# Will this change to a Trainium2 kernel pass its check?

The kernel runs 3 model parts in a row (gemma270, modernb, openelm) on the 8 cores of one Trainium2 chip. It is written with Tile and Bass and kept as a source tree under src/, which a build step joins into one file. The check builds it, runs it in the instruction-level simulator with the race detector on, and compares the outputs with a reference. The source before the change passes.

## The change

~~~diff
--- a/src/common/stream.py
+++ b/src/common/stream.py
@@ -1,8 +1,15 @@
 from src.common.arena import BF16
-RING = 12
+RING, PIECE, WINDOW = 32, 5 * 1024, 3
+class Load:
+    def __init__(self, tensor, dst, src, span):
+        self.tensor, self.dst, self.src, self.span = tensor, dst, src, span
+    def pieces(self):
+        count = self.dst.shape[1]
+        step = max(1, PIECE * count // (self.span.stop - self.span.start))
+        return [slice(i, min(i + step, count)) for i in range(0, count, step)]
 class Stream:
     def __init__(self, k):
-        self.k, self.shelf, self.loads, self.sent, self.live = k, k.arena.shelf["ring"], [], 0, {}
+        self.k, self.shelf, self.loads, self.sent, self.piece, self.live = k, k.arena.shelf["ring"], [], 0, 0, {}
         self.sems = [k.tc.alloc_semaphore(f"stream{i}") for i in range(RING)]
     def plan(self, name, shape, src, rows=None, view=None):
         size = 2
@@ -12,24 +19,38 @@
             self.shelf.reopen()
         first = self.shelf.at
         tensor = self.shelf.put(name, shape, BF16)
-        self.loads.append((tensor, view(tensor[:]) if view else tensor[:rows], src, range(first, self.shelf.at)))
+        self.loads.append(Load(tensor, view(tensor[:]) if view else tensor[:rows], src, range(first, self.shelf.at)))
         return tensor
-    def send(self, most=None):
-        k = self.k
-        while self.sent < len(self.loads) and most != 0:
-            tensor, dst, src, span = self.loads[self.sent]
-            if any(span.start < other.stop and other.start < span.stop for other in self.live.values()):
+    def ready(self, most):
+        out = []
+        for load in self.loads[self.sent : self.sent + (most or len(self.loads))]:
+            if any(load.span.start < other.stop and other.start < load.span.stop for other in self.live.values()):
                 break
-            sem = self.sems[self.sent % RING]
-            with k.tc.tile_critical(name=f"stream{self.sent}", done={(sem, 16): [tensor[:]]}):
-                k.nc.sync.dma_start(dst, src).then_inc(sem, 16)
-            self.live[tensor.name] = span
-            self.sent += 1
-            most = most and most - 1
-    def free(self, *tensors):
+            self.live[load.tensor.name] = load.span
+            out.append(load)
+        return out
+    def send(self, most=None, behind=()):
+        nc, loads, table, under_way = self.k.nc, self.ready(most), {}, []
+        if not loads:
+            return
+        with self.k.tc.tile_critical(name=f"stream{self.sent}", done=table):
+            if behind:
+                nc.sync.keepalive_nop([nc.sync.lower_ap(t[:]) for t in behind])
+            for load in loads:
+                for piece in load.pieces():
+                    if len(under_way) >= WINDOW:
+                        nc.sync.wait_ge(*under_way[-WINDOW])
+                    sem = self.sems[self.piece % RING]
+                    under_way.append((sem, 16 * sum(sem is other for other, _ in under_way) + 16))
+                    nc.sync.dma_start(load.dst[:, piece], load.src[:, piece]).then_inc(sem, 16)
+                    table[under_way[-1]] = [load.tensor[:]]
+                    self.piece += 1
+                self.sent += 1
+            table[under_way[-1]].extend(t[:] for t in behind)
+    def free(self, *tensors, behind=()):
         for tensor in tensors:
             del self.live[tensor.name]
-        self.send()
+        self.send(behind=behind)
 def packed(matrix, rows=128):
     return matrix.rearrange("(p c) n -> p c n", p=rows)
 def blocks(matrix, rows=128):
--- a/src/gemma/config.py
+++ b/src/gemma/config.py
@@ -7,7 +7,7 @@
         self.name, self.first, self.n = name, first, count
         self.tiles = range(first // 32, (first + count) // 32)
         self.keys = range(first // 16, (first + count) // 16)
-        self.half = HT // 4
+        self.turns = -(-HT * count // 512)
 A, B = Group("a", 0, 64), Group("b", 64, 96)
 GROUPS = (A, B)
 OWNER = [g for g in GROUPS for _ in g.keys]
@@ -19,8 +19,8 @@
 TURN = (4, 5)
 MIX = 6
 OUT = {A: (7, 6), B: (7, 6)}
-GATE = {A: (0, 1, 2, 3), B: (4, 5, 2, 3)}
-DOWN = {A: (0, 1), B: (6, 7)}
+GATE = {A: ((0, 2), (1, 3)), B: ((4, 5), (0, 2), (1, 3), (4, 5))}
+DOWN = {A: (6, 7), B: (0, 1)}
 def runs(b):
     tiles = list(range(2 * b + 2))
     return [tiles[i : i + 4] for i in range(0, len(tiles), 4)]
--- a/src/gemma/gate.py
+++ b/src/gemma/gate.py
@@ -4,26 +4,18 @@
 from src.gemma.config import CH, GATE, HT
 ACT = mybir.ActivationFunctionType
 ALU = mybir.AluOpType
-def project(k, l, t, w):
-    nc, n = k.nc, t.n
-    banks = [k.arena.bank[i] for i in GATE[t.g]]
-    with Section(k, f"g{l}_gate_{t.g.name}") as s:
-        made = []
-        for i in range(HT // 4):
-            gel, own = t.gel[i % 2], banks[2 * (i % 2) : 2 * (i % 2) + 2]
-            if i > 1:
-                s.wait(nc.tensor, made[i - 2])
-            for bank, wt in zip(own, (w.gate, w.up)):
-                for j in range(4):
-                    for ch in range(CH):
-                        mm = nc.tensor.matmul(wide(bank, [4, n])[:, j, :], wt[:, ch, 4 * i + j :: HT], t.h[:, ch, :], start=ch == 0, stop=ch == CH - 1)
-                if wt is w.gate:
-                    s.wait(nc.scalar, s.pe(mm))
-            upped = s.pe(mm)
-            if i > 1:
-                s.wait(nc.scalar, made[i - 2])
-            gelled = s.act(nc.scalar.activation(gel[:], wide(own[0], [4, n]), ACT.Gelu_apprx_tanh))
-            s.wait(nc.vector, upped, gelled)
-            made.append(s.dve(nc.vector.tensor_tensor(t.hid[:, 4 * i : 4 * i + 4, :], gel[:], wide(own[1], [4, n]), ALU.mult)))
-        s.ends(pe=[w.gate, w.up, t.h, *banks], act=[banks[0], banks[2], *t.gel], dve=[banks[1], banks[3], *t.gel, t.hid])
+def project(k, l, t, w, i):
+    nc, n, gel, tiles = k.nc, t.n, t.gel[i % 2], HT // t.g.turns
+    bg, bu = (k.arena.bank[j] for j in GATE[t.g][i])
+    with Section(k, f"g{l}_gate_{t.g.name}{i}") as s:
+        for bank, wt in ((bg, w.gate), (bu, w.up)):
+            for j in range(tiles):
+                for ch in range(CH):
+                    mm = nc.tensor.matmul(wide(bank, [tiles, n])[:, j, :], wt[:, ch, tiles * i + j :: HT], t.h[:, ch, :], start=ch == 0, stop=ch == CH - 1)
+            if wt is w.gate:
+                s.wait(nc.scalar, s.pe(mm))
+        gelled = s.act(nc.scalar.activation(gel[:], wide(bg, [tiles, n]), ACT.Gelu_apprx_tanh))
+        s.wait(nc.vector, s.pe(mm), gelled)
+        s.dve(nc.vector.tensor_tensor(t.hid[:, tiles * i : tiles * i + tiles, :], gel[:], wide(bu, [tiles, n]), ALU.mult))
+        s.ends(pe=[w.gate, w.up, t.h, bg, bu], act=[bg, gel], dve=[bu, gel, t.hid])
 
--- a/src/gemma/plan.py
+++ b/src/gemma/plan.py
@@ -31,7 +31,7 @@
         self.qt = work("g_qt" + s, [P, HALVES, HEADS, n])
         self.qu = work("g_qu" + s, [P, HALVES, HEADS, n])
         end, k.arena.shelf["work"].at = k.arena.shelf["work"].at, back
-        self.gel = [work(f"g_gel{i}" + s, [P, 4, n]) for i in range(2)]
+        self.gel = [work(f"g_gel{i}" + s, [P, HT // g.turns, n]) for i in range(2)]
         self.hid = work("g_hid" + s, [P, HT, n])
         assert k.arena.shelf["work"].at <= end
         k.arena.shelf["work"].at = end
--- a/src/gemma/query.py
+++ b/src/gemma/query.py
@@ -19,20 +19,18 @@
             s.wait(nc.scalar, asked)
             gained = s.act(nc.scalar.activation(t.qg[:, e], pq, ACT.Copy, scale=pl.qnorm.cols[:, e, l : l + 1]))
             s.act(nc.scalar.activation(t.qsq[:, e].rearrange("p b h a -> p h b a"), pq.rearrange("p h (b a) -> p h b a", a=32), ACT.Square))
-            s.wait(nc.gpsimd, gained)
-            cosed = s.pool(nc.gpsimd.tensor_tensor(t.qt[:, e], t.qg[:, e], t.cos[:].unsqueeze(1).broadcast_to([128, HEADS, n]), ALU.mult))
-        s.wait(nc.vector, gained)
+            s.wait(nc.vector, gained)
+            s.dve(nc.vector.tensor_tensor(t.qt[:, e], t.qg[:, e], t.cos[:].unsqueeze(1).broadcast_to([128, HEADS, n]), ALU.mult))
         for e in range(HALVES):
             turned = s.dve(nc.vector.tensor_tensor(t.qu[:, e], t.qg[:, 1 - e], t.sin[:, e, :].unsqueeze(1).broadcast_to([128, HEADS, n]), ALU.mult))
-        s.wait(nc.vector, turned, cosed)
+        s.wait(nc.vector, turned)
         for e in range(HALVES):
             split = [a[:, e].rearrange("p h (b a) -> p h b a", a=32) for a in (t.qt, t.qu)]
             s.dve(nc.vector.tensor_tensor(t.q[:, e].rearrange("p b h a -> p h b a"), *split, ALU.add))
         s.ends(
             pe=[w.q, t.h, *banks],
             act=[*banks, t.qg, t.qsq, pl.qnorm.cols],
-            pool=[t.qg, t.cos, t.qt],
-            dve=[t.qg, t.sin, t.qt, t.qu, t.q],
+            dve=[t.qg, t.cos, t.sin, t.qt, t.qu, t.q],
         )
 def roots(k, l, t):
     nc, c, n, bank = k.nc, k.c, t.n, k.arena.bank[ROWS[t.g]]
--- a/src/schedule.py
+++ b/src/schedule.py
@@ -1,3 +1,4 @@
+from functools import partial
 from src.common import consts, exchange, gains, matrices
 from src.common.arena import BF16, Arena
 from src.common.order import Lanes
@@ -31,11 +32,10 @@
     pid = nc.sync.partition_id()
     for g in GROUPS:
         load.rows(k, pl.tok[g], pid)
-    k.stream.send(2)
+    k.stream.send(3)
     load.small(k, pid)
     for g in GROUPS:
         load.turns(k, pl.tok[g], pid)
-    k.stream.send()
     consts.build(k)
     nc.scalar.preload_act_table_set("natural_log_exp_and_others")
     for g in GROUPS:
@@ -51,7 +51,6 @@
 def gemma(k, l):
     nc, pl, w = k.nc, k.g, k.gw[l]
     a, b = (pl.tok[g] for g in GROUPS)
-    last = l == 1
     for t in (a, b):
         kv.project(k, l, t, w)
         exchange.gather(
@@ -60,29 +59,34 @@
             (pl.vals[t.g][:], t.vs[:], "R (c p) f -> S (R p) c f", {"p": 16}),
         )
         query.project(k, l, t, w)
+    for t in (a, b):
         query.roots(k, l, t)
-    k.stream.free(w.k, w.v, w.q)
-    for t in (a, b):
-        for i in t.g.tiles:
-            attn.score(k, l, t, i)
-            attn.turn(k, l, t, i)
-            attn.mix(k, l, t, i)
-    for t in (a, b):
-        proj.out(k, l, t, w)
-        norm.post(k, f"g{l}_out", t, OUT[t.g], pl.norm[2 + l])
-        norm.pre(k, f"g{l}_out", t, OUT[t.g][1], pl.norm[4 + l])
+    k.stream.free(w.k, w.v, w.q, behind=[pl.keys[B], pl.vals[B]])
+    score, turn, mix = ({i: partial(f, k, l, t, i) for t in (a, b) for i in t.g.tiles} for f in (attn.score, attn.turn, attn.mix))
+    score[0](), score[1](), turn[0](), score[2](), mix[0](), turn[1](), mix[1]()
+    proj.out(k, l, a, w)
+    score[3](), turn[2]()
+    norm.post(k, f"g{l}_out", a, OUT[A], pl.norm[2 + l])
+    mix[2](), score[4](), turn[3]()
+    norm.pre(k, f"g{l}_out", a, OUT[A][0], pl.norm[4 + l])
+    mix[3](), turn[4](), mix[4]()
+    proj.out(k, l, b, w)
     k.stream.free(w.o)
+    norm.post(k, f"g{l}_out", b, OUT[B], pl.norm[2 + l])
+    norm.pre(k, f"g{l}_out", b, OUT[B][1], pl.norm[4 + l])
     nc.scalar.preload_act_table_set("gelu_apprx_tanh_and_others")
     for t in (a, b):
-        gate.project(k, l, t, w)
+        for i in range(t.g.turns):
+            gate.project(k, l, t, w, i)
     k.stream.free(w.gate, w.up)
     nc.scalar.preload_act_table_set("natural_log_exp_and_others")
     for t in (a, b):
         proj.down(k, l, t, w)
+    k.stream.free(w.down)
+    for t in (a, b):
         norm.post(k, f"g{l}_down", t, DOWN[t.g], pl.norm[6 + l])
-        if not last:
+        if l == 0:
             norm.pre(k, f"g{l}_down", t, DOWN[t.g][1], pl.norm[1])
-    k.stream.free(w.down)
 def modernb(k):
     nc, pl, w = k.nc, k.m, k.mw
     a, b = (k.g.tok[g] for g in GROUPS)
~~~

## Review

The change rewrites src/common/stream.py around pieces, a window of waits and one critical per send, and it reshapes gel. What shapes do the weight loads and the shared work tiles have in the plan?

~~~text
$ cat -n src/gemma/plan.py | sed -n '1,75p'
1	from src.common.arena import F32, P
2	from src.common.gains import Gains
3	from src.common.stream import couples, packed
4	from src.gemma.config import CH, D, GROUPS, HALVES, HEADS, HT
5	class Tokens:
6	    def __init__(self, k, g):
7	        work, n, s = k.arena.shelf["work"].put, g.n, "_" + g.name
8	        self.g, self.n = g, n
9	        self.rows = work("g_rows" + s, [n, D])
10	        self.turns = work("g_turns" + s, [n, 2, P])
11	        self.x = work("g_x" + s, [P, CH, n], F32)
12	        self.sq = work("g_sq" + s, [P, CH, n])
13	        self.rs = work("g_rs" + s, [P, n], F32)
14	        self.y = work("g_y" + s, [P, CH, n], F32)
15	        self.h = work("g_h" + s, [P, CH, n])
16	        self.cos = work("g_cos" + s, [P, n])
17	        self.sin = work("g_sin" + s, [P, 2, n])
18	        self.kg = work("g_kg" + s, [P, HALVES, n])
19	        self.ksq = work("g_ksq" + s, [P, HALVES, n])
20	        self.kt = work("g_kt" + s, [P, HALVES, n], F32)
21	        self.ku = work("g_ku" + s, [P, HALVES, n], F32)
22	        self.rk = work("g_rk" + s, [P, n], F32)
23	        self.ks = work("g_ks" + s, [P, HALVES, n])
24	        self.vs = work("g_vs" + s, [n, 256])
25	        self.q = work("g_q" + s, [P, HALVES, n // 32, HEADS, 32])
26	        self.rq = work("g_rq" + s, [P, n // 32], F32)
27	        self.mix = work("g_mix" + s, [P, HALVES, HEADS, n])
28	        back = k.arena.shelf["work"].at
29	        self.qg = work("g_qg" + s, [P, HALVES, HEADS, n])
30	        self.qsq = work("g_qsq" + s, [P, HALVES, n // 32, HEADS, 32])
31	        self.qt = work("g_qt" + s, [P, HALVES, HEADS, n])
32	        self.qu = work("g_qu" + s, [P, HALVES, HEADS, n])
33	        end, k.arena.shelf["work"].at = k.arena.shelf["work"].at, back
34	        self.gel = [work(f"g_gel{i}" + s, [P, 4, n]) for i in range(2)]
35	        self.hid = work("g_hid" + s, [P, HT, n])
36	        assert k.arena.shelf["work"].at <= end
37	        k.arena.shelf["work"].at = end
38	class Plan:
39	    def __init__(self, k):
40	        work, wire, const = (k.arena.shelf[n].put for n in ("work", "wire", "const"))
41	        self.tok = {g: Tokens(k, g) for g in GROUPS}
42	        self.p = [work(f"g_p{i}", [P, 1280]) for i in range(2)]
43	        self.pt = [work(f"g_pt{i}", [P, 10, P]) for i in range(2)]
44	        self.diag = [work(f"g_diag{i}", [P, P]) for i in range(2)]
45	        self.stat = [work(f"g_stat{i}", [P, 16], F32) for i in range(2)]
46	        self.keys = {g: wire(f"g_keys_{g.name}", [P, 8, HALVES, g.n]) for g in GROUPS}
47	        self.vals = {g: wire(f"g_vals_{g.name}", [P, g.n // 16, 256]) for g in GROUPS}
48	        self.causal = const("g_causal", [P, 256])
49	        self.places = const("g_places", [P, 257], F32)
50	        self.norm = Gains(k, "g_norm", ["gemma270_g_" + n for n in ("a", "a2", "m", "m2")], D, True, 1.0, D**0.5)
51	        self.qnorm = Gains(k, "g_qnorm", ["gemma270_g_qn"], 256, False, 0.0, 16.0 * 0.0625)
52	        self.knorm = Gains(k, "g_knorm", ["gemma270_g_kn"], 256, False, 0.0, 16.0)
53	class Weights:
54	    def __init__(self, k, layer):
55	        def plan(name, rows, cols, split=packed, view=None):
56	            return k.stream.plan(f"g{layer}_{name}", [P, rows // P, cols], split(k.ins["gemma270_w_" + name][layer, :, :]), view=view)
57	        self.k, self.v, self.q = plan("k", D, 256), plan("v", D, 256), plan("q", D, 1024)
58	        self.o = plan("o", 1024, D, couples, lambda t: t.rearrange("p (h e) n -> p h e n", e=2))
59	        self.gate, self.up, self.down = plan("gate", D, 2048), plan("up", D, 2048), plan("down", 2048, D)
~~~

The plan shows gate and up with 2048 columns, and g_gel and g_hid placed from the offset of g_qg on, with an assert that they end no later than g_qu. What values do HT, the half count and the bank tables have in the config, which decides whether the new turns cover every hidden tile?

~~~text
$ cat -n src/gemma/config.py | sed -n '1,50p'
1	D, CH = 640, 5
2	HEADS, HALVES = 4, 2
3	HT = 16
4	EPS = 1e-6
5	class Group:
6	    def __init__(self, name, first, count):
7	        self.name, self.first, self.n = name, first, count
8	        self.tiles = range(first // 32, (first + count) // 32)
9	        self.keys = range(first // 16, (first + count) // 16)
10	        self.half = HT // 4
11	A, B = Group("a", 0, 64), Group("b", 64, 96)
12	GROUPS = (A, B)
13	OWNER = [g for g in GROUPS for _ in g.keys]
14	ENTER = {A: (0, 1, 2), B: (3, 4, 5)}
15	KV = {A: (0, 1, 2), B: (5, 6, 7)}
16	QUERY = {A: (3, 4), B: (0, 1)}
17	ROWS = {A: 2, B: 7}
18	SCORE = {0: (0,), 1: (1,), 2: (2, 3), 3: (0, 1), 4: (2, 3, 0)}
19	TURN = (4, 5)
20	MIX = 6
21	OUT = {A: (7, 6), B: (7, 6)}
22	GATE = {A: (0, 1, 2, 3), B: (4, 5, 2, 3)}
23	DOWN = {A: (0, 1), B: (6, 7)}
24	def runs(b):
25	    tiles = list(range(2 * b + 2))
26	    return [tiles[i : i + 4] for i in range(0, len(tiles), 4)]
~~~

HT is 16, so for B (count 96) turns is 16*96/512 = 3 and tiles is 16//3 = 5, which covers 15 of 16 hidden tiles, although GATE[B] lists four pairs. Hazards: (1) hidden tile 15 of B; (2) stream semaphores, window and queue; (3) gather behind the stream; (4) bank sharing in the new order; (5) GpSimd cosine moved; (6) OUT, DOWN banks. Does proj.down read all 16 tiles?

~~~text
$ cat -n src/gemma/proj.py | sed -n '1,50p'
1	from concourse import mybir
2	from src.common.arena import wide
3	from src.common.order import Section
4	from src.gemma.config import CH, DOWN, HALVES, HEADS, HT, OUT
5	ACT = mybir.ActivationFunctionType
6	def out(k, l, t, w):
7	    pairs = [(w.o[:, 2 * h + e, :], t.mix[:, e, h, :]) for h in range(HEADS) for e in range(HALVES)]
8	    project(k, f"g{l}_out_{t.g.name}", t, OUT[t.g], pairs, [w.o, t.mix])
9	def down(k, l, t, w):
10	    project(k, f"g{l}_down_{t.g.name}", t, DOWN[t.g], [(w.down[:, i, :], t.hid[:, i, :]) for i in range(HT)], [w.down, t.hid])
11	def project(k, name, t, banks, pairs, read):
12	    nc, n, bank = k.nc, t.n, k.arena.bank[banks[0]]
13	    with Section(k, name) as s:
14	        y = wide(bank, [CH, n])
15	        for m in range(CH):
16	            for i, (wt, act) in enumerate(pairs):
17	                mm = nc.tensor.matmul(y[:, m, :], wt[:, m::CH], act, start=i == 0, stop=i == len(pairs) - 1)
18	        s.wait(nc.scalar, s.pe(mm))
19	        s.act(nc.scalar.activation(t.sq[:], y, ACT.Square))
20	        s.ends(pe=[*read, bank], act=[bank, t.sq])
~~~

Lines 9 and 10 of proj.py read t.hid[:, i, :] for i in range(HT), so hidden tile 15 of B is read while no turn of the new gate writes it. How does the arena place overlapping tiles, and does it release an older tile when a later one takes its bytes?

~~~text
$ cat -n src/common/arena.py | sed -n '1,80p'
1	from concourse import mybir
2	F32, BF16 = mybir.dt.float32, mybir.dt.bfloat16
3	WIDTH = {F32: 4, BF16: 2}
4	P = 128
5	MAP = {
6	    "const": (0, 7 * 1024),
7	    "wire": (7 * 1024, 13 * 1024),
8	    "work": (20 * 1024, 50 * 1024),
9	    "side": (70 * 1024, 17 * 1024),
10	    "cache": (87 * 1024, 10 * 1024),
11	    "ring": (97 * 1024, 110 * 1024),
12	}
13	class Shelf:
14	    def __init__(self, arena, name):
15	        self.arena, self.name = arena, name
16	        first, size = MAP[name]
17	        self.first, self.at, self.end = arena.base + first, arena.base + first, arena.base + first + size
18	    def reopen(self):
19	        self.at = self.first
20	    def put(self, name, shape, dtype=BF16):
21	        size = WIDTH[dtype]
22	        for n in shape[1:]:
23	            size *= n
24	        here = self.at
25	        self.at = here + (size + 31) // 32 * 32
26	        assert self.at <= self.end, f"shelf {self.name} is full at {name}: {self.at - self.end} bytes over"
27	        return self.arena.at(name, shape, dtype, here)
28	class Arena:
29	    def __init__(self, nc):
30	        self.nc = nc
31	        total = max(first + size for first, size in MAP.values())
32	        self.base = (nc.sbuf_base + 63) // 64 * 64
33	        nc.alloc_sbuf_tensor("slab", [P, self.base - nc.sbuf_base + total], mybir.dt.uint8)
34	        self.shelf = {name: Shelf(self, name) for name in MAP}
35	        self.bank = [nc.alloc_psum_tensor(f"bank{i}", [P, 512], F32) for i in range(8)]
36	    def at(self, name, shape, dtype, offset):
37	        return self.nc.alloc_sbuf_tensor_at(name, list(shape), dtype, offset=offset)
38	def wide(bank, dims):
39	    return cut(bank[:], dims)
40	def half(bank, dims):
41	    return cut(bank[:].bitcast(BF16), dims)
42	def cut(ap, dims):
43	    size = 1
44	    for n in dims:
45	        size *= n
46	    ap = ap[:, :size]
47	    if len(dims) == 1:
48	        return ap
49	    names = "abcde"[: len(dims)]
50	    return ap.rearrange(f"p ({' '.join(names)}) -> p {' '.join(names)}", **dict(zip(names, dims)))
~~~

Shelf.put lines show only placement by offset with no release of an older tile. For the stream, where do the pages in docs explain tile_critical and done?

~~~text
$ grep -rnE 'done=|done table|tile_critical' docs
(library or docs, not printed)
~~~

The grep pointed to docs/trainium-docs/programming-models/02-tile.md, lines 118 to 160, for sections with done. What do these lines require of values within one section and of waits?

~~~text
$ cat -n docs/trainium-docs/programming-models/02-tile.md | sed -n '116,172p'
(library or docs, not printed)
~~~

For a section with done=, that page counts the listed values from the section's entry (line 147). The order inside one body is left to the kernel, so inside one send the rotation rests on the window's own waits. Which of g_p, g_pt, g_diag, g_stat and the banks do score, turn and mix read and write?

~~~text
$ cat -n src/gemma/attn.py | sed -n '1,80p'
1	from concourse import mybir
2	from src.common.arena import wide
3	from src.common.order import Section
4	from src.gemma.config import HALVES, HEADS, MIX, OWNER, SCORE, TURN, runs
5	ACT = mybir.ActivationFunctionType
6	ALU = mybir.AluOpType
7	AX = mybir.AxisListType
8	def score(k, l, t, b):
9	    nc, pl, c, own = k.nc, k.g, k.c, b - t.g.tiles[0]
10	    keys, p, stat = pl.keys, pl.p[b % 2], pl.stat[b % 2]
11	    banks = [k.arena.bank[i] for i in SCORE[b]]
12	    rq, top, floor = t.rq[:, own : own + 1], stat[:, 3:4], stat[:, 4:5]
13	    with Section(k, f"g{l}_score{b}") as s:
14	        for i, run in enumerate(runs(b)):
15	            g, out, last = OWNER[run[0]], wide(banks[i], [128 * len(run)]), run[-1] == 2 * b + 1
16	            lo = 16 * (run[0] - g.keys[0])
17	            for e in range(HALVES):
18	                kk = keys[g][:, :, e, lo : lo + 16 * len(run)].rearrange("p r (c a) -> p c r a", a=16)
19	                mm = nc.tensor.matmul(out, t.q[:, e, own].rearrange("p h a -> p (h a)"), kk, start=e == 0, stop=e == 1)
20	                if last and e == 0:
21	                    nc.tensor.matmul(out[:, 128 * len(run) - 256 :], c.ident(), pl.causal[:], start=False, stop=False)
22	            scored = s.pe(mm)
23	            s.wait(nc.vector, scored)
24	            topped = s.dve(nc.vector.tensor_reduce(stat[:, i : i + 1], out, AX.X, ALU.max))
25	        s.wait(nc.vector, topped)
26	        if len(banks) > 1:
27	            topped = s.dve(nc.vector.tensor_reduce(top, stat[:, : len(banks)], AX.X, ALU.max))
28	            s.wait(nc.vector, topped)
29	        floored = s.dve(nc.vector.scalar_tensor_tensor(floor, top if len(banks) > 1 else stat[:, 0:1], -1.0, rq, ALU.mult, ALU.mult))
30	        s.wait(nc.scalar, floored)
31	        for i, run in enumerate(runs(b)):
32	            out = wide(banks[i], [128 * len(run)])
33	            s.act(nc.scalar.activation(p[:, 128 * run[0] : 128 * run[-1] + 128], out, ACT.Exp, bias=floor, scale=rq, accum_out=stat[:, 5 + i : 6 + i]))
34	        seen = [keys[g] for g in dict.fromkeys(OWNER[run[0]] for run in runs(b))]
35	        s.ends(pe=[t.q, *seen, c.eye, pl.causal, *banks], dve=[*banks, stat, t.rq], act=[*banks, p, stat, t.rq])
36	def turn(k, l, t, b):
37	    nc, pl, c = k.nc, k.g, k.c
38	    p, pt, diag, stat = (a[b % 2] for a in (pl.p, pl.pt, pl.diag, pl.stat))
39	    banks = [k.arena.bank[i] for i in TURN]
40	    with Section(k, f"g{l}_turn{b}") as s:
41	        n = len(runs(b))
42	        total, inv = stat[:, 8:9], stat[:, 9:10]
43	        if n > 1:
44	            s.wait(nc.vector, s.dve(nc.vector.tensor_reduce(total, stat[:, 5 : 5 + n], AX.X, ALU.add)))
45	        s.wait(nc.vector, s.dve(nc.vector.reciprocal(inv, total if n > 1 else stat[:, 5:6])))
46	        s.wait(nc.tensor, s.dve(nc.vector.tensor_scalar(diag[:], c.ident(), inv, None, ALU.mult)))
47	        copied = []
48	        for i, run in enumerate(runs(b)):
49	            out = wide(banks[i % 2], [len(run), 128])
50	            if i > 1:
51	                s.wait(nc.tensor, copied[i - 2])
52	            for j, kt in enumerate(run):
53	                mm = nc.tensor.matmul(out[:, j, :], p[:, 128 * kt : 128 * kt + 128], diag[:], start=True, stop=True)
54	            turned = s.pe(mm)
55	            dst = pt[:, run[0] : run[-1] + 1, :]
56	            if i % 2:
57	                s.wait(nc.vector, turned)
58	                copied.append(s.dve(nc.vector.tensor_copy(dst, out)))
59	            else:
60	                s.wait(nc.scalar, turned)
61	                copied.append(s.act(nc.scalar.activation(dst, out, ACT.Copy)))
62	        s.ends(pe=[p, diag, *banks[:n]], dve=[stat, c.eye, diag, *([pt, banks[1]] if n > 1 else [])], act=[pt, banks[0]])
63	def mix(k, l, t, b):
64	    nc, pl, own = k.nc, k.g, b - t.g.tiles[0]
65	    vals, pt, bank = pl.vals, pl.pt[b % 2], k.arena.bank[MIX]
66	    with Section(k, f"g{l}_mix{b}") as s:
67	        out = wide(bank, [HALVES, HEADS, 32])
68	        for e in range(HALVES):
69	            for kt in range(2 * b + 2):
70	                v = vals[OWNER[kt]][:, kt - OWNER[kt].keys[0], e::2]
71	                mm = nc.tensor.matmul(out[:, e].rearrange("p h a -> p (h a)"), v, pt[:, kt, :], start=kt == 0, stop=kt == 2 * b + 1)
72	        s.wait(nc.vector, s.pe(mm))
73	        s.dve(nc.vector.tensor_copy(t.mix[:, :, :, 32 * own : 32 * own + 32], out))
74	        seen = [vals[g] for g in dict.fromkeys(OWNER[: 2 * b + 2])]
75	        s.ends(pe=[*seen, pt, bank], dve=[bank, t.mix])
~~~

In the new order each turn(i) precedes the next score of the same parity and each mix(i) precedes the next turn of that parity, and mix reads neither g_stat nor g_p, so g_p, g_pt, g_stat and g_diag hold. MIX is bank 6. Which banks do norm.post and norm.pre use, and does anything stay in a bank between them?

~~~text
$ cat -n src/gemma/norm.py | sed -n '1,60p'
1	from concourse import mybir
2	from src.common import norms
3	from src.common.arena import wide
4	from src.common.order import Section
5	from src.gemma.config import CH, D, EPS
6	ALU = mybir.AluOpType
7	def post(k, name, t, banks, gain):
8	    nc, n, c = k.nc, t.n, k.c
9	    by, bs = (k.arena.bank[i] for i in banks)
10	    with Section(k, f"{name}_post_{t.g.name}") as s:
11	        y, total = wide(by, [CH, n]), wide(bs, [n])
12	        summed = norms.sums(k, s, total, t.sq)
13	        rooted = norms.root(k, s, t.rs[:], total, c.eps(D, EPS), summed)
14	        normed = norms.scaled(k, s, t.y, y, gain, t.rs[:], [rooted])
15	        s.wait(nc.vector, normed)
16	        s.dve(nc.vector.tensor_tensor(t.x[:], t.x[:], t.y[:], ALU.add))
17	        s.ends(pe=[t.sq, c.ones, bs], act=[bs, t.rs, c.epsilon], dve=[by, t.rs, t.y, t.x, k.g.norm.cols])
18	def pre(k, name, t, bank, gain):
19	    nc, n, c, bank = k.nc, t.n, k.c, k.arena.bank[bank]
20	    with Section(k, f"{name}_pre_{t.g.name}") as s:
21	        total = wide(bank, [n])
22	        summed = norms.squares(k, s, total, t.x[:], t.sq[:], [])
23	        rooted = norms.root(k, s, t.rs[:], total, c.eps(D, EPS), summed)
24	        norms.scaled(k, s, t.h, t.x[:], gain, t.rs[:], [rooted])
25	        s.ends(pe=[t.sq, c.ones, bank], act=[t.x, t.sq, bank, t.rs, c.epsilon], dve=[t.x, t.rs, t.h, k.g.norm.cols])
~~~

In the query file the cosine moves from GpSimd to the vector engine. Which accesses, waits and banks does query.py have in project and roots?

~~~text
$ cat -n src/gemma/query.py | sed -n '1,60p'
1	from concourse import mybir
2	from src.common import norms
3	from src.common.arena import wide
4	from src.common.order import Section
5	from src.gemma.config import CH, EPS, HALVES, HEADS, QUERY, ROWS
6	ACT = mybir.ActivationFunctionType
7	ALU = mybir.AluOpType
8	def project(k, l, t, w):
9	    nc, n, pl = k.nc, t.n, k.g
10	    banks = [k.arena.bank[i] for i in QUERY[t.g]]
11	    with Section(k, f"g{l}_query_{t.g.name}") as s:
12	        for e in range(HALVES):
13	            pq = wide(banks[e], [HEADS, n])
14	            for h in range(HEADS):
15	                at = 256 * h + 128 * e
16	                for ch in range(CH):
17	                    mm = nc.tensor.matmul(pq[:, h, :], w.q[:, ch, at : at + 128], t.h[:, ch, :], start=ch == 0, stop=ch == CH - 1)
18	            asked = s.pe(mm)
19	            s.wait(nc.scalar, asked)
20	            gained = s.act(nc.scalar.activation(t.qg[:, e], pq, ACT.Copy, scale=pl.qnorm.cols[:, e, l : l + 1]))
21	            s.act(nc.scalar.activation(t.qsq[:, e].rearrange("p b h a -> p h b a"), pq.rearrange("p h (b a) -> p h b a", a=32), ACT.Square))
22	            s.wait(nc.gpsimd, gained)
23	            cosed = s.pool(nc.gpsimd.tensor_tensor(t.qt[:, e], t.qg[:, e], t.cos[:].unsqueeze(1).broadcast_to([128, HEADS, n]), ALU.mult))
24	        s.wait(nc.vector, gained)
25	        for e in range(HALVES):
26	            turned = s.dve(nc.vector.tensor_tensor(t.qu[:, e], t.qg[:, 1 - e], t.sin[:, e, :].unsqueeze(1).broadcast_to([128, HEADS, n]), ALU.mult))
27	        s.wait(nc.vector, turned, cosed)
28	        for e in range(HALVES):
29	            split = [a[:, e].rearrange("p h (b a) -> p h b a", a=32) for a in (t.qt, t.qu)]
30	            s.dve(nc.vector.tensor_tensor(t.q[:, e].rearrange("p b h a -> p h b a"), *split, ALU.add))
31	        s.ends(
32	            pe=[w.q, t.h, *banks],
33	            act=[*banks, t.qg, t.qsq, pl.qnorm.cols],
34	            pool=[t.qg, t.cos, t.qt],
35	            dve=[t.qg, t.sin, t.qt, t.qu, t.q],
36	        )
37	def roots(k, l, t):
38	    nc, c, n, bank = k.nc, k.c, t.n, k.arena.bank[ROWS[t.g]]
39	    with Section(k, f"g{l}_roots_{t.g.name}") as s:
40	        rows = wide(bank, [n // 32])
41	        for b in range(n // 32):
42	            for e in range(HALVES):
43	                mm = nc.tensor.matmul(rows[:, b : b + 1], t.qsq[:, e, b].rearrange("p h a -> p (h a)"), c.ones[:, 0:1], start=e == 0, stop=e == 1)
44	        norms.root(k, s, t.rq[:], rows, c.eps(256, EPS), s.pe(mm))
45	        s.ends(pe=[t.qsq, c.ones, bank], act=[bank, t.rq, c.epsilon])
~~~

query.py shows qu and q on the vector engine behind the waits of lines 24 and 27, and the diff puts qt there too, behind a vector wait for gained. norm.post reads y from the bank that proj.project filled in an earlier section; for A the new order puts score 3 and turn 2 between them, which use banks 0, 1, 4 and 5 and not bank 7, so those hazards close. The check has to notice a read of g_hid_b tile 15, whose bytes an earlier tile held. Which library lines speak of unwritten or stale reads in the simulator?

~~~text
$ grep -rnE '[Uu]ninitiali[sz]ed|unwritten|stale (read|bytes|data)|never written' lib/concourse
(library or docs, not printed)
~~~

The grep pointed to lib/concourse/bass_interp_rust.pyi, lines 453 to 465, which name a check of unwritten or foreign bytes with default True. What exactly does the check raise on there, unwritten bytes, foreign bytes, or both?

~~~text
$ cat -n lib/concourse/bass_interp_rust.pyi | sed -n '445,475p'
(library or docs, not printed)
~~~

By the stub's comment at lines 461 to 463, while check_uninitialized_reads is on (its default), reading bytes that are unwritten, or that another tensor wrote last, raises. The hazards of stream, attention order and banks show no failure on the lines read; hidden tile 15 of B stays open and weighs most. What does the check print for the changed kernel?

## Verdict

1. Config: HT = 16 and B has 96 tokens, so turns = 16*96/512 = 3, although GATE[B] lists four pairs. The new gate takes tiles = 16//3 = 5, so turns 0 to 2 write hidden tiles 0 to 14 of B. For A, 2 turns of 8 write all 16.
2. Before, gate.py looped HT // 4 times over 4 tiles and wrote all 16.
3. proj.py line 10 still reads t.hid[:, i, :] for i in range(HT), thus tile 15.
4. Bytes from the start of g_qg_b (plan.py lines 28 to 35): g_qg, g_qsq and g_qt take 1536 each, so g_qu spans 4608 to 6144. Two g_gel take 960 each, so g_hid starts at 1920 and tile 15 spans 1920 + 15*192 = 4800 to 4992, inside g_qu, which query.py line 26 wrote.
5. Semaphores order this read, since it follows the section that lists t.hid; the missing part is the write. By the simulator stub, with check_uninitialized_reads on (its default), reading bytes that are unwritten, or that another tensor wrote last, raises. Whether the check keeps that default was not read.
6. Stream: with done=, values count from section entry, and an increment that a body makes on its own core's listed semaphore waits until the count of the section before is complete (lines 147 and 157 of the page). The keepalive waits for an earlier gather.
7. Attention: each turn(i) precedes the next score of its parity, each mix(i) the next turn; for A, the norm.pre behind the output projection takes bank 7 after norm.post has read it.
8. Likely outcome: layer 0 stops at the down projection of B.

Forecast: bad read.

## The check

~~~text
tile_stack_gemma270_modernb_openelm.py: 36 modules, 1565 lines
E   concourse.bass_interp.WorkerFailure: Worker process crashed during simulation: 1 (exit code 1), 2 (exit code 1), 3 (exit code 1), 4 (exit code 1), 5 (exit code 1), 6 (exit code 1), 7 (exit code 1), 8 (exit code 1)
E   Worker 1 raised RuntimeError: Attempt to read data for sbuf tensor timed_kernel/g_hid_b_154 (id: 65) accessed memory that's potentially conflicting with
E     - timed_kernel/g_qu_b_151 (debug: Some(OpDebugInfo(OpDebugInfoData { op_name: None, tensorizer_id: None, filename: Some("tile_stack_gemma270_modernb_openelm.py"), lineno: Some(40), bass_funcname: Some("common_arena__Arena.at"), kernel_name: Some("test_tile_stack_gemma270_modernb_openelm:timed_kernel"), 
E    [len(self.mem_ids) = 209]
E   caused by RuntimeError: in instruction I-1764: OpDebugInfo(OpDebugInfoData { op_name: None, tensorizer_id: None, filename: Some("tile_stack_gemma270_modernb_openelm.py"), lineno: Some(656), bass_funcname: Some("gemma_proj__project"), kernel_name: Some("test_tile_stack_gemma270_modernb_openelm:timed_kernel"), 
E   (The other workers' errors are in this exception's `raised`, and on stderr.)
1 failed
~~~

## Finding the cause

The check reports the read of g_hid_b_154 in gemma_proj__project as conflicting with g_qu_b_151, which matches the unwritten hidden tile 15 of B. The cause lies in the count of turns in config.py. Does the kernel pass once turns divides HT and the tiles still fit a bank?

The message names g_hid_b read in gemma_proj__project over bytes that g_qu_b holds. proj.py line 10 reads t.hid[:, i, :] for all 16 hidden tiles. The change set self.turns = -(-HT * count // 512) in config.py, which is 16*96/512 = 3 for B. gate.project then takes tiles = HT // t.g.turns = 5, and its three turns write 3*5 = 15 tiles, because 16 is not a multiple of 3. Tile 15 of g_hid_b stays unwritten; its bytes, 4800 to 4992 from the start of g_qg_b, lie in g_qu_b (4608 to 6144), which query.project wrote earlier in the layer. GATE[B] lists four bank pairs, which fits four turns of four tiles. For A the value 2 divides 16.

~~~diff
--- a/src/gemma/config.py
+++ b/src/gemma/config.py
@@ -7,7 +7,7 @@
         self.name, self.first, self.n = name, first, count
         self.tiles = range(first // 32, (first + count) // 32)
         self.keys = range(first // 16, (first + count) // 16)
-        self.turns = -(-HT * count // 512)
+        self.turns = next(t for t in (1, 2, 4, 8, 16) if HT * count <= 512 * t)
 A, B = Group("a", 0, 64), Group("b", 64, 96)
 GROUPS = (A, B)
 OWNER = [g for g in GROUPS for _ in g.keys]
~~~

With turns 2 for A and 4 for B, the gate writes 16 hidden tiles in both groups, with 8*64 = 512 and 4*96 = 384 columns per bank. The read of g_hid_b likely finds its own bytes, and the check likely passes, as no other failure showed on the lines read.

~~~text
tile_stack_gemma270_modernb_openelm.py: 36 modules, 1565 lines
Relative error of output 0 in the simulator: 5.852e-03
Relative error of output 1 in the simulator: 6.634e-03
Relative error of output 2 in the simulator: 6.999e-03
1 passed
~~~

## Why

In src/gemma/config.py the change sets turns to -(-HT * count // 512), which gives 3 for group B. gate.project then takes 16 // 3 = 5 tiles per turn, so hidden tiles 0 to 14 of g_hid_b are written, while proj.down reads all 16. Tile 15 lies on bytes of g_qu_b, and the check stopped in gemma_proj__project at a read of g_hid_b potentially conflicting with g_qu_b. Replacing only the turns line made the kernel pass; this also shrinks B's g_gel tiles and moves g_hid_b off g_qu_b, so the run alone does not separate placement from the missing write. For B, 3 turns of 5 left one tile that proj.down reads unwritten and failed; 4 rounds of 4, in the source before and in the version that passed, wrote all 16.

Read before the verdict: src/gemma/plan.py:1-75, src/gemma/config.py:1-50, src/gemma/proj.py:1-50, src/common/arena.py:1-80, docs/trainium-docs/programming-models/02-tile.md:116-172, src/gemma/attn.py:1-80, src/gemma/norm.py:1-60, src/gemma/query.py:1-60, lib/concourse/bass_interp_rust.pyi:445-475.
